# Will this change to a Trainium2 kernel pass its check?

The kernel runs 3 model parts in a row (lintf, moonenc, read2) on the 8 cores of one Trainium2 chip. It is written with Tile and Bass and kept as a source tree under src/, which a build step joins into one file. The check builds it, runs it in the instruction-level simulator with the race detector on, and compares the outputs with a reference. The source before the change passes.

## The change

~~~diff
--- a/src/lintf/mlp.py
+++ b/src/lintf/mlp.py
@@ -1,6 +1,7 @@
 from concourse import mybir
-from src.common import exchange, pipe, ready, stream, warm
+from src.common import exchange, pipe, ready, stream
 from src.lintf import config as C
+from src.read2 import table
 ACTF = mybir.ActivationFunctionType
 def up(e):
     pe, w = e.pe, e.sb("w_mup")
@@ -27,7 +28,7 @@
         eng = e.act if n else e.dve
         eng.wait_ge(e.sem("m_dn"), d + 1)
         (eng.copy(out, src) if n else eng.tensor_copy(out, src)).then_inc(e.sem(f"m_y{n}"), 1)
-def run(e, early, late, n):
+def run(e, early, late, n, units):
     s, sb = e.sem, e.sb
     done = {
         (s("m_up"), 4): [sb("h2T_a0")[:]],
@@ -47,8 +48,8 @@
             n = stream.feed(e, done, late, n)
             up(e)
             down(e)
-            warm.claim(e, done, 4)
-            warm.fill(e, 4, 8, last=True)
+            table.claim(e, done, *units, banks=[4, 5, 6, 7])
+            table.flips(e, *units, banks=[4, 5, 6, 7])
         for k in (0, 1):
             exchange.scatter(cc, sb(f"yr{k}")[:], sb(f"yT{k}")[:], "R p S c t -> S p R c t", slot=k)
     return n
--- a/src/moonenc/layer.py
+++ b/src/moonenc/layer.py
@@ -44,7 +44,7 @@
             warm.fill(e, 2, 8, last=True)
         exchange.scatter(cc, sb("m_mix_r")[:], sb("m_mixT")[:], "R p (S t) -> S p R t", block=True)
     return n
-def block(e, layer, x_name, loads, n, mid, units):
+def block(e, layer, x_name, loads, late, n, mid, units):
     s, sb, x, last = e.sem, e.sb, e.sb(x_name), layer == C.LAYERS - 1
     out = sb("m_y") if last else sb("m_x")
     got = sb("r_x") if last else sb("m_qkvT")
@@ -68,6 +68,8 @@
         with e.tc.tile_critical(name="moon_block", done=done):
             e.sp.wait_ge(s("b_o"), 1)
             n = stream.feed(e, done, loads, n)
+            e.sp.wait_ge(s("b_up"), 3)
+            n = stream.feed(e, done, late, n)
             mlp.project(e, x[:, 0:416])
             table.claim(e, done, *mid, banks=[6, 7], act_only=True)
             table.flips_on_act(e, mid[0], 0, mid[1], banks=[6, 7])
--- a/src/schedule.py
+++ b/src/schedule.py
@@ -18,15 +18,15 @@
         n = stream.section(e, lintf.residual(ins), n, "load_residual")
         n = front.run(e, [*lintf.middle(ins), *table[:2]], n)
         consts.table(e)
-        n = project.run(e, [*lintf.late(ins), *moonenc.small(ins)], n, (0, 5))
-        n = mlp.run(e, [*moonenc.up(ins, 0), *moonenc.bias(ins), *table[2:5]], [*moonenc.qkv(ins, 0), *table[5:6]], n)
+        n = project.run(e, [*lintf.late(ins), *moonenc.small(ins), *table[2:4]], n, (0, 5))
+        n = mlp.run(e, [*moonenc.up(ins, 0), *moonenc.bias(ins), *table[4:7]], [*moonenc.qkv(ins, 0), *table[7:8]], n, (5, 5))
         consts.pad(e)
-        handover.run(e, (5, 7))
+        handover.run(e, (10, 3))
         consts.moon(e)
-        n = layer.attention(e, [*moonenc.out(ins, 0), *moonenc.down(ins, 0), *table[6:10], *moonenc.qkv(ins, 1)], n, (12, 2))
-        n = layer.block(e, 0, "y0", [*moonenc.out(ins, 1), *read2.gains(ins), *table[10:12]], n, (14, 3), (17, 8))
-        n = layer.attention(e, [*moonenc.up(ins, 1), *moonenc.down(ins, 1)], n, (25, 0))
-        n = layer.block(e, 1, "m_x", [*read2.gate(ins), *read2.down(ins)], n, (25, 3), (28, 2))
+        n = layer.attention(e, [*moonenc.out(ins, 0), *moonenc.down(ins, 0), *table[8:9]], n, (13, 2))
+        n = layer.block(e, 0, "y0", [*moonenc.out(ins, 1), *moonenc.qkv(ins, 1), *read2.gains(ins), *table[9:10]], moonenc.up(ins, 1), n, (15, 3), (18, 3))
+        n = layer.attention(e, [*moonenc.down(ins, 1), *table[10:12]], n, (21, 2))
+        n = layer.block(e, 1, "m_x", [*read2.gate(ins), *read2.down(ins)], [], n, (23, 3), (26, 4))
         read2_run.before(e)
         read2_run.after(e, rows, outs)
         nc.sync.dma_start(outs[2][:, :], e.sb("r_out")[:])
~~~

## Review

The change moves table flips into the lintf MLP, adds a late feed to the moonenc block and rearranges the load lists. How does src/schedule.py order the sections, and which load lists and unit ranges does it pass before the change?

~~~text
$ cat -n src/schedule.py | sed -n '1,60p'
1	from concourse import mybir
2	from src.common import arena, consts, own, stream
3	from src.common.env import Env
4	from src.lintf import front, mlp, plan as lintf, project
5	from src.moonenc import handover, layer, plan as moonenc
6	from src.read2 import plan as read2, run as read2_run
7	def run(tc, ins, outs):
8	    e = Env(tc, ins, outs)
9	    nc, table = tc.nc, read2.table(ins)
10	    rows = [nc.dram_tensor(f"y{k}_rows", [768, outs[k].shape[1]], arena.BF) for k in (0, 1)]
11	    with nc.sbuf_tensor("arena", [128, arena.SIZE], mybir.dt.uint8), tc.manual_schedule():
12	        consts.build(e)
13	        n = stream.section(e, lintf.first(ins), 0, "load_first")
14	        n = stream.section(e, lintf.vectors(ins), n, "load_vectors", e.act)
15	        own.load(e, e.sb("x_own"), ins["lintf_x"])
16	        for name in ("cos", "sin"):
17	            own.load(e, e.sb(f"m_{name}"), ins[f"moonenc_{name}"])
18	        n = stream.section(e, lintf.residual(ins), n, "load_residual")
19	        n = front.run(e, [*lintf.middle(ins), *table[:2]], n)
20	        consts.table(e)
21	        n = project.run(e, [*lintf.late(ins), *moonenc.small(ins)], n, (0, 5))
22	        n = mlp.run(e, [*moonenc.up(ins, 0), *moonenc.bias(ins), *table[2:5]], [*moonenc.qkv(ins, 0), *table[5:6]], n)
23	        consts.pad(e)
24	        handover.run(e, (5, 7))
25	        consts.moon(e)
26	        n = layer.attention(e, [*moonenc.out(ins, 0), *moonenc.down(ins, 0), *table[6:10], *moonenc.qkv(ins, 1)], n, (12, 2))
27	        n = layer.block(e, 0, "y0", [*moonenc.out(ins, 1), *read2.gains(ins), *table[10:12]], n, (14, 3), (17, 8))
28	        n = layer.attention(e, [*moonenc.up(ins, 1), *moonenc.down(ins, 1)], n, (25, 0))
29	        n = layer.block(e, 1, "m_x", [*read2.gate(ins), *read2.down(ins)], n, (25, 3), (28, 2))
30	        read2_run.before(e)
31	        read2_run.after(e, rows, outs)
32	        nc.sync.dma_start(outs[2][:, :], e.sb("r_out")[:])
~~~

How does the feed in src/common/stream.py order loads, and what does it wait for or place?

~~~text
$ cat -n src/common/stream.py | sed -n '1,80p'
1	RING = 16
2	def feed(e, done, loads, first, queue=None):
3	    for k, (name, src, *view) in enumerate(loads, first):
4	        sem, dst = e.sem(f"ring{k % RING}"), e.sb(name)
5	        assert (sem, 16) not in done, f"{name}: more than {RING} loads in a section"
6	        done[(sem, 16)] = [dst[:]]
7	        (queue or e.sp).dma_start(view[0](dst) if view else dst[:], src).then_inc(sem, 16)
8	    return first + len(loads)
9	def section(e, loads, first, label, queue=None):
10	    done = {}
11	    with e.tc.tile_critical(name=label, done=done):
12	        return feed(e, done, loads, first, queue)
~~~

In src/common/stream.py each load takes semaphore ring{k % 16}, and a 17th in one section fails an assertion. In src/moonenc/layer.py, what stands ahead of the new wait on b_up on the SP queue?

~~~text
$ cat -n src/moonenc/layer.py | sed -n '1,80p'
1	from concourse import mybir
2	from src.common import evac, exchange, ready, stream, warm
3	from src.moonenc import attend, config as C, mlp, norm, qkv
4	from src.read2 import table
5	ACTF = mybir.ActivationFunctionType
6	def attention(e, loads, n, units):
7	    s, sb, tiles = e.sem, e.sb, C.TILES
8	    done = {
9	        (s("a_v"), 2): [], (s("a_s"), 2 * tiles): [],
10	        (s("a_max"), 3 * tiles): [e.pairs[0][:], sb("m_max")[:]],
11	        (s("a_sT"), tiles): [sb("m_qkvT")[:], sb("m_negm")[:]],
12	        (s("a_p"), tiles): [e.pairs[1][:], e.pairs[2][:]],
13	        (s("a_mix"), tiles): [sb("m_vaug")[:], *(sb(f"m_pT{k}")[:] for k in range(3))],
14	        (s("a_mixn"), 4): [sb("m_inv")[:]],
15	        (s("a_mix_tp"), 2): [sb("m_mixn")[:]],
16	        (s("a_mixT0"), 1): [sb("m_mixT")[:], e.pairs[3][:]], (s("a_mixT1"), 1): [sb("m_mixT")[:], e.pairs[3][:]],
17	        (s("a_spare"), 1): [sb("spare")[:], sb("power")[:]],
18	    }
19	    ready.touch(e, e.pe, "ident", banks=range(8))
20	    with exchange.meet(e, [sb("m_mix_r")]) as cc:
21	        with e.tc.tile_critical(name="moon_attend", done=done):
22	            e.sp.wait_ge(s("a_s"), 1)
23	            n = stream.feed(e, done, loads, n)
24	            warm.claim(e, done, 2)
25	            attend.rowmax(e, 0)
26	            attend.values(e)
27	            for j in range(tiles):
28	                if j + 1 < tiles:
29	                    attend.rowmax(e, j + 1)
30	                attend.weights(e, j)
31	                if j == 5:
32	                    attend.divide(e, 0)
33	                if j > 0:
34	                    attend.mix(e, j - 1)
35	            attend.turn(e, 0)
36	            attend.mix(e, 5)
37	            attend.divide(e, 1)
38	            warm.fill(e, 2, 3)
39	            attend.turn(e, 1)
40	            evac.table(e, ACTF.Gelu_apprx_tanh).then_inc(s("a_spare"), 1)
41	            if units[1]:
42	                table.claim(e, done, *units, banks=[0, 1])
43	                table.flips(e, *units, banks=[0, 1])
44	            warm.fill(e, 2, 8, last=True)
45	        exchange.scatter(cc, sb("m_mix_r")[:], sb("m_mixT")[:], "R p (S t) -> S p R t", block=True)
46	    return n
47	def block(e, layer, x_name, loads, n, mid, units):
48	    s, sb, x, last = e.sem, e.sb, e.sb(x_name), layer == C.LAYERS - 1
49	    out = sb("m_y") if last else sb("m_x")
50	    got = sb("r_x") if last else sb("m_qkvT")
51	    chain = 8 if last else 15
52	    done = {
53	        (s("b_o"), 1): [sb("m_mix_r")[:], sb("mw_o")[:]],
54	        (s("b_ln"), chain): [x[:], sb("m_st")[:], sb("m_mv")[:], sb("m_n")[:], sb("m_gm")[:], e.pairs[0][:]],
55	        (s("b_xb"), 1): [sb("m_bdown")[:]],
56	        (s("b_up"), 3): [sb("mw_up")[:], sb("m_h2T")[:]],
57	        (s("b_hid"), 3): [e.pairs[1][:], e.pairs[2][:]],
58	        (s("b_dn"), 1): [sb("m_hid")[:], sb("mw_down")[:]],
59	        (s("b_y"), 1): [sb("m_xb")[:], sb("m_x")[:], out[:], e.pairs[2][:]],
60	    }
61	    done[(s("b_spare"), 1)] = [sb("spare")[:], sb("power")[:]]
62	    if not last:
63	        done[(s("b_ln"), chain)] += [sb("m_x")[:], sb("m_ga")[:]]
64	        qkv.claim(e, done)
65	    ready.touch(e, e.pe, "mw_o", "mw_up", "mw_down", banks=range(8))
66	    ready.touch(e, e.dve, x_name, "m_gm")
67	    with exchange.meet(e, [got], sems=2) as cc:
68	        with e.tc.tile_critical(name="moon_block", done=done):
69	            e.sp.wait_ge(s("b_o"), 1)
70	            n = stream.feed(e, done, loads, n)
71	            mlp.project(e, x[:, 0:416])
72	            table.claim(e, done, *mid, banks=[6, 7], act_only=True)
73	            table.flips_on_act(e, mid[0], 0, mid[1], banks=[6, 7])
74	            norm.to_features(e, sb("m_x")[:], sb("m_h2T")[:104], sb("m_gm")[:, layer, :], 1, s("b_ln"), 1)
75	            mlp.carry(e, layer)
76	            warm.claim(e, done, 4)
77	            warm.fill(e, 4, 4)
78	            mlp.up(e)
79	            mlp.down(e, out[:])
80	            if not last:
~~~

Before the change src/moonenc/layer.py feeds one list after b_o reaches 1, and line 56 lists b_up 3; the change adds a second feed after b_up 3. In lines 78 to 97, does layer 0 itself read mw_qkv, which the change now loads within this same block?

~~~text
$ cat -n src/moonenc/layer.py | sed -n '76,97p'
76	            warm.claim(e, done, 4)
77	            warm.fill(e, 4, 4)
78	            mlp.up(e)
79	            mlp.down(e, out[:])
80	            if not last:
81	                warm.fill(e, 4, 10)
82	            if not last:
83	                norm.to_features(e, sb("m_x")[:], sb("m_hT")[:], sb("m_ga")[:, layer + 1, :], 1, s("b_ln"), 8)
84	                qkv.project(e, s("b_ln"), 15)
85	                qkv.rotate(e)
86	                qkv.flip(e)
87	            evac.table(e, ACTF.Exp).then_inc(s("b_spare"), 1)
88	            if units[1]:
89	                table.claim(e, done, *units, banks=[0, 1])
90	                table.flips(e, *units, banks=[0, 1])
91	            warm.fill(e, 4, 14 if last else 8, last=True)
92	        if last:
93	            for k, (lo, width) in enumerate(((0, 416), (416, 160))):
94	                exchange.gather(cc, got[:, lo : lo + width], out[0:16, 0:width], "R a f -> S (R a) f", slot=k)
95	        else:
96	            qkv.send(cc, e)
97	    return n
~~~

The block's section starts with a wait on b_o, and the block calls qkv.claim for the first layer at src/moonenc/layer.py line 64. In src/moonenc/qkv.py, who reads mw_qkv, and what does that reader wait for?

~~~text
$ cat -n src/moonenc/qkv.py | sed -n '1,51p'
1	from concourse import mybir
2	from src.common import exchange, pipe
3	from src.common.arena import BF
4	from src.moonenc import config as C
5	ALU = mybir.AluOpType
6	def project(e, chain, n):
7	    e.pe.wait_ge(chain, n)
8	    for k, bank in enumerate((4, 5, 3)):
9	        last = pipe.accumulate(e.pe, e.bank(bank, [96, 416]), [(e.sb("m_hT")[:, c, :], e.sb("mw_qkv")[:, c, k, :]) for c in range(C.KC)])
10	        if k:
11	            last.then_inc(e.sem("q_ps"), 1)
12	def rotate(e):
13	    v, s, rot, qk = e.dve, e.sem("q_rot"), e.sb("m_rot"), e.sb("m_qk")
14	    ps = e.bank(4, [96, 1024]).rearrange("p (n f) -> p n f", n=2)[:, :, 0:416].rearrange("p n (h d) -> p n h d", h=8)
15	    x = [ps[:, :, :, k : C.ROT : 2] for k in (0, 1)]
16	    cos, sin = (e.sb(n)[:].unsqueeze(1).unsqueeze(1).to_broadcast([96, 2, 8, 16]) for n in ("m_cos", "m_sin"))
17	    v.wait_ge(e.sem("q_ps"), 1)
18	    for k, (a, t) in enumerate(((x[0], cos), (x[1], sin), (x[1], cos), (x[0], sin))):
19	        last = v.tensor_tensor(rot[:, k], a, t, ALU.mult)
20	    last.then_inc(s, 1)
21	    v.wait_ge(s, 1)
22	    v.tensor_tensor(qk[:, :, :, 0 : C.ROT : 2], rot[:, 0], rot[:, 1], ALU.subtract)
23	    v.tensor_tensor(qk[:, :, :, 1 : C.ROT : 2], rot[:, 2], rot[:, 3], ALU.add).then_inc(s, 1)
24	    e.act.wait_ge(e.sem("q_ps"), 2)
25	    e.act.copy(e.sb("m_v")[:], e.bank(3, [96, 416])).then_inc(e.sem("q_cp"), 1)
26	    e.act.wait_ge(s, 1)
27	    e.act.copy(qk[:, :, :, C.ROT :], ps[:, :, :, C.ROT :]).then_inc(e.sem("q_cp"), 1)
28	def flip(e):
29	    ident, send = e.sb("ident"), e.sb("m_send")
30	    ps = [e.bank(bank, [52, 8, 96], BF) for bank in (2, 6, 7)]
31	    src = [e.sb("m_v")[:].rearrange("p (h d) -> p h d", h=8), e.sb("m_qk")[:, 0], e.sb("m_qk")[:, 1]]
32	    for k, slot in enumerate((2, 0, 1)):
33	        e.pe.wait_ge(e.sem("q_cp"), min(k + 1, 2))
34	        if k == 1:
35	            e.pe.wait_ge(e.sem("q_rot"), 2)
36	        pipe.transposes(e.pe, [(ps[k][:, h, :], src[k][:, h, :]) for h in range(8)], ident[:]).then_inc(e.sem("q_tp"), 1)
37	        eng = e.dve if k == 1 else e.act
38	        eng.wait_ge(e.sem("q_tp"), k + 1)
39	        (eng.tensor_copy if k == 1 else eng.copy)(send[:, :, slot, :], ps[k]).then_inc(e.sem(f"q_out{k % 2}"), 1)
40	def claim(e, done):
41	    s, sb = e.sem, e.sb
42	    done[(s("q_out0"), 1)] = [e.pairs[1][:]]
43	    done[(s("q_out0"), 2)] = [sb("m_send")[:], e.pairs[3][:]]
44	    done[(s("q_out1"), 1)] = [sb("m_send")[:], e.pairs[3][:]]
45	    done[(s("q_ps"), 2)] = [sb("m_hT")[:], sb("mw_qkv")[:]]
46	    done[(s("q_rot"), 2)] = [sb("m_rot")[:], sb("m_cos")[:], sb("m_sin")[:]]
47	    done[(s("q_cp"), 2)] = [e.pairs[2][:]]
48	    done[(s("q_tp"), 3)] = [sb("m_qk")[:], sb("m_v")[:], sb("ident")[:]]
49	def send(cc, e):
50	    out = e.sb("m_qkvT")[0:52].rearrange("p n (r t) -> p n r t", r=8)
51	    exchange.scatter(cc, out, e.sb("m_send")[:], "R p S n t -> S p n R t")
~~~

In src/moonenc/layer.py the block lists b_up 3 as the release of mw_up and m_h2T. In src/moonenc/mlp.py, who increments b_up, b_o and b_dn, and does the third increment of b_up come after the last read of mw_up?

~~~text
$ cat -n src/moonenc/mlp.py | sed -n '1,34p'
1	from concourse import mybir
2	from src.common import pipe
3	from src.moonenc import config as C
4	ALU, ACTF = mybir.AluOpType, mybir.ActivationFunctionType
5	def project(e, x):
6	    ps = e.bank(0, [96, 416])
7	    pipe.accumulate(e.pe, ps, [(e.sb("m_mix_r")[:, r, :], e.sb("mw_o")[:, r, :]) for r in range(8)]).then_inc(e.sem("b_o"), 1)
8	    e.dve.wait_ge(e.sem("b_o"), 1)
9	    e.dve.tensor_tensor(e.sb("m_x")[:], ps, x, ALU.add).then_inc(e.sem("b_ln"), 1)
10	    e.dve.wait_ge(e.sem("b_ln"), 1)
11	def carry(e, layer):
12	    e.pool.wait_ge(e.sem("b_ln"), 8)
13	    e.pool.tensor_tensor(e.sb("m_xb")[:], e.sb("m_x")[:], e.sb("m_bdown")[:, layer, :], ALU.add).then_inc(e.sem("b_xb"), 1)
14	def up(e):
15	    w, h = e.sb("mw_up"), e.sb("m_h2T")
16	    e.pe.wait_ge(e.sem("b_ln"), 8)
17	    for k, (lo, hi) in enumerate(((0, 5), (5, 10), (10, 13))):
18	        ps = e.bank(2 + k, [128, hi - lo, 96])
19	        for m in range(lo, hi):
20	            last = pipe.accumulate(e.pe, ps[:, m - lo, :], [(w[: 104 + (c == 3), c, m::13], h[: 104 + (c == 3), c, :]) for c in range(C.KC)])
21	        last.then_inc(e.sem("b_up"), 1)
22	        e.act.wait_ge(e.sem("b_up"), k + 1)
23	        e.act.activation(e.sb("m_hid")[:, lo:hi, :], ps, ACTF.Gelu_apprx_tanh).then_inc(e.sem("b_hid"), 1)
24	def down(e, out):
25	    ps, hid, w = e.bank(5, [96, 416]), e.sb("m_hid"), e.sb("mw_down")
26	    for m in range(C.MC):
27	        if m % 5 == 0:
28	            e.pe.wait_ge(e.sem("b_hid"), m // 5 + 1)
29	        last = e.pe.matmul(ps, hid[:, m, :], w[:, m, :], start=m == 0, stop=m == C.MC - 1)
30	    last.then_inc(e.sem("b_dn"), 1)
31	    e.dve.wait_ge(e.sem("b_dn"), 1)
32	    e.dve.wait_ge(e.sem("b_xb"), 1)
33	    e.dve.tensor_tensor(out, ps, e.sb("m_xb")[:], ALU.add).then_inc(e.sem("b_y"), 1)
34	    e.dve.wait_ge(e.sem("b_y"), 1)
~~~

The feeds of both blocks are known from src/schedule.py lines 26 to 29. In src/moonenc/plan.py, which tiles do up, out, down, qkv, bias and small load, and how many loads does each add?

~~~text
$ cat -n src/moonenc/plan.py | sed -n '1,16p'
1	def small(ins):
2	    i = {k[8:]: v for k, v in ins.items() if k.startswith("moonenc_")}
3	    return [(f"m_{n.replace('_', '')}", i[n][:, :].rearrange("l (p c) -> p l c", c=4)) for n in ("g_a", "g_m")]
4	def qkv(ins, layer):
5	    return [("mw_qkv", ins[f"moonenc_w_{n}"][layer].rearrange("(p c) e -> p c e", c=4), lambda t, k=k: t[:, :, k, :]) for k, n in enumerate("qkv")]
6	def out(ins, layer):
7	    return [("mw_o", ins["moonenc_w_o"][layer].rearrange("(r p) n -> p r n", p=52))]
8	def up(ins, layer):
9	    return [
10	        ("mw_up", ins["moonenc_w_up"][layer].rearrange("(p c) n -> p c n", c=4), lambda t: t[:104]),
11	        ("mw_up", ins["moonenc_b_up"][layer : layer + 1, :], lambda t: t[104:105, 3, :]),
12	    ]
13	def down(ins, layer):
14	    return [("mw_down", ins["moonenc_w_down"][layer].rearrange("(p m) n -> p m n", m=13))]
15	def bias(ins):
16	    return [("m_bdown", ins["moonenc_b_down"][:, :].unsqueeze(0).to_broadcast([96, 2, 416]))]
~~~

Layer 0's block reads mw_qkv itself: src/moonenc/layer.py line 84 calls qkv.project, whose PE waits on b_ln 15 alone at src/moonenc/qkv.py line 7, and src/moonenc/plan.py line 5 makes three mw_qkv loads. In src/common/env.py, how does e.sb resolve a tile, and does it attach any wait?

~~~text
$ cat -n src/common/env.py | sed -n '1,30p'
1	from src.common import arena, sems
2	class Env:
3	    def __init__(self, tc, ins, outs):
4	        self.tc, self.nc, self.ins, self.outs = tc, tc.nc, ins, outs
5	        nc = tc.nc
6	        self.pe, self.act, self.dve, self.pool, self.sp = nc.tensor, nc.scalar, nc.vector, nc.gpsimd, nc.sync
7	        self.base, self.placed, self.sems = nc.sbuf_base + 31 & ~31, {}, {}
8	        self.pairs = arena.psum(nc)
9	    def sb(self, name):
10	        if name not in self.placed:
11	            offset, shape, dtype = arena.PLAN[name]
12	            self.placed[name] = self.nc.alloc_sbuf_tensor_at(name, shape, dtype, offset=self.base + offset)
13	        return self.placed[name]
14	    def sem(self, name):
15	        name = sems.OF.get(name, name)
16	        if name not in self.sems:
17	            self.sems[name] = self.tc.alloc_semaphore(name)
18	        return self.sems[name]
19	    def bank(self, k, shape, dtype=arena.F32):
20	        pair = self.pairs[k // 2][:] if dtype is arena.F32 else self.pairs[k // 2][:].bitcast(dtype)
21	        n = 1
22	        for d in shape[1:]:
23	            n *= d
24	        flat = pair.rearrange("p b f -> p (b f)")
25	        start = (k % 2) * (flat.shape[1] // 2)
26	        ap = flat[: shape[0], start : start + n]
27	        if len(shape) == 2:
28	            return ap
29	        names = "abcd"[: len(shape) - 1]
30	        return ap.rearrange(f"p ({' '.join(names)}) -> p {' '.join(names)}", **dict(zip(names, shape[1:])))
~~~

The block's reader of mw_qkv shows a PE wait on b_ln and none on a ring semaphore. Over the whole of src/, where do the ring semaphores or any touch appear, so that a hidden wait for a load could exist?

~~~text
$ grep -rnE 'ring[{0-9]|touch|def claim|def fill|wait_ge\(.*ring' src
src/common/warm.py:1:def fill(e, bank, n, last=False):
src/common/warm.py:7:def claim(e, done, *banks):
src/common/stream.py:4:        sem, dst = e.sem(f"ring{k % RING}"), e.sb(name)
src/common/ready.py:1:def touch(e, eng, *names, banks=()):
src/moonenc/handover.py:14:    ready.touch(e, e.pe, "ident", "mw_qkv", banks=range(8))
src/moonenc/handover.py:15:    ready.touch(e, e.dve, "xb", "m_ga", "m_cos", "m_sin")
src/moonenc/layer.py:19:    ready.touch(e, e.pe, "ident", banks=range(8))
src/moonenc/layer.py:65:    ready.touch(e, e.pe, "mw_o", "mw_up", "mw_down", banks=range(8))
src/moonenc/layer.py:66:    ready.touch(e, e.dve, x_name, "m_gm")
src/moonenc/qkv.py:40:def claim(e, done):
src/read2/run.py:5:    ready.touch(e, e.pe, "ident", *(f"{t}{k}" for t in ("tabT", "tab") for k in range(12)), banks=range(8))
src/read2/run.py:9:    ready.touch(e, e.pe, "r_wd0", "r_wd1")
src/read2/run.py:10:    ready.touch(e, e.dve, "r_x", "r_go")
src/read2/run.py:21:    ready.touch(e, e.pe, "ident", banks=(0, 1))
src/read2/table.py:14:def claim(e, done, first, count, banks, act_only=False):
src/read2/table.py:30:            e.pe.wait_ge(s(f"t_ev{k % 2}"), (k - ring) // 2 + 1)
src/read2/table.py:42:            e.pe.wait_ge(s("u_ev"), k - ring + 1)
src/lintf/mlp.py:40:    ready.touch(e, e.pe, "w_mup", "w_mdown", banks=(4, 5, 6, 7))
src/lintf/mlp.py:41:    ready.touch(e, e.act, "vec2")
src/lintf/project.py:45:    p.wait_ge(e.sem(f"ring{n % stream.RING}"), 16)
src/lintf/project.py:61:    ready.touch(e, e.pe, "w_o", banks=(0, 1, 2, 3))
src/lintf/project.py:62:    ready.touch(e, e.dve, "xb")
~~~

The named hazard is mw_qkv: loaded and read in one section. Which pages of docs/ describe tile_critical and the semantics of its section, including waits between engines inside it?

~~~text
$ grep -rnE 'tile_critical|critical section' docs
(library or docs, not printed)
~~~

The docs grep pointed to docs/trainium-docs/programming-models/02-tile.md lines 118 to 140: the body is raw and no wait is added between its instructions; src/common/env.py line 15 maps semaphore names through sems.OF. In src/common/sems.py, does b_up share a semaphore with a name counted in the same section?

~~~text
$ cat -n src/common/sems.py | sed -n '1,26p'
1	SHARED = {
2	    "pe0": "in_tp o_ps m_up f_ps b_o d_ps s_l e_ps",
3	    "pe1": "in_qk_ps o_tp m_dn b_up s_t",
4	    "pe2": "in_v_ps a_s b_dn s_o",
5	    "pe3": "in_s_ps a_sT q_tp",
6	    "pe4": "in_mix a_mix q_ps",
7	    "pe5": "in_mix_tp a_mix_tp u_ps",
8	    "dve0": "in_ln o_hn f_y b_y d_y s_m e_dg",
9	    "dve1": "in_hT_v o_hT0 m_y0 s_acc e_out1",
10	    "dve5": "in_v a_mixT1",
11	    "dve2": "in_qk a_max q_out1",
12	    "dve3": "in_mixn a_mixn q_rot",
13	    "dve4": "in_hn s_sum",
14	    "act0": "in_hT_a o_hT1 m_gelu b_hid s_p e_out0",
15	    "act1": "in_elu m_y1 a_p s_al",
16	    "act5": "q_out0",
17	    "act2": "in_mixT a_mixT0 s_pT q_cp",
18	    "act4": "u_ev",
19	    "act3": "o_spare f_spare a_spare b_spare",
20	    "pool0": "in_vec o_xb",
21	    "pool1": "in_xb o_vec b_xb",
22	    "pool2": "in_rstd",
23	    "chain0": "o_ln f_ln b_ln g_n d_n e_c",
24	    "chain1": "g_h d_t",
25	}
26	OF = {name: shared for shared, names in SHARED.items() for name in names.split()}
~~~

The docs grep pointed to docs/trainium-docs/programming-models/02-tile.md line 118, which says that a section body is raw. What do lines 112 to 172 say of done, of the entry of a section, and of what happens to its semaphores between sections?

~~~text
$ cat -n docs/trainium-docs/programming-models/02-tile.md | sed -n '112,172p'
(library or docs, not printed)
~~~

The sems lines showed b_up alone on pe1 among the block's names; line 169 of the Tile page leaves the order among a body's own instructions to the kernel. The grep over src/ found one ring wait, src/lintf/project.py line 45. Does the check report the unordered mw_qkv load and read?

## Verdict

1. The change moves moonenc.qkv(ins, 1) from the attention section into layer 0's block and moves table loads, flips and the mw_up load.
2. Before, mw_qkv was loaded in an earlier section, so Tile ordered PE's read in the block behind it. Between two instructions of one section's body Tile puts no wait (02-tile.md line 118).
3. Now SP starts three mw_qkv loads after b_o 1 (layer.py lines 69 to 70), and PE reads mw_qkv in qkv.project (layer.py line 84, qkv.py line 9) after b_ln 15 alone. The one ring wait in src/ is project.py line 45; the touch at layer.py line 65 omits mw_qkv and precedes the loads. Nothing orders write and read: this likely fires.
4. mw_up: SP waits for b_up 3, raised after its last matmul (moonenc/mlp.py lines 20 to 21); b_up is alone on pe1 among the block's names. Closed.
5. SP's b_up wait: PE waits for no load inside the block, so a deadlock is unlikely; the engine of the collectives was not read. Open, light.
6. Step 3 weighs most: data race.

Forecast: data race.

## The check

~~~text
tile_stack_lintf_moonenc_read2.py: 40 modules, 1423 lines
E   concourse.bass_interp.WorkerRaceCondition: Worker process crashed during simulation: 1 (exit code 1), 2 (exit code 1), 3 (exit code 1), 4 (exit code 1), 5 (exit code 1), 6 (exit code 1), 7 (exit code 1), 8 (exit code 1)
E   Worker 1 raised bass_rust.RaceCondition: Single-core race (core 0)
E   READ(timed_kernel/mw_qkv_989) without proper synchronization with prior op WRITE(timed_kernel/mw_qkv_989) that updates ring7 to 48, but this READ only waited on ring7 >= 32. The prior op is SDMA packets on HWDGE queue of SP (qSPDynamicHW) engines 0,1,2,3,4,5,6,7,8,9,10,11,12 (#55 on engine 0).
E   Prior Instruction I-1805 :  SP DMACopy wait:S[ring0]>=48 out=[dt.bfloat16@timed_kernel/mw_qkv_989_set:[[4992, 104], [1248, 4], [1, 416]]] in=[dt.bfloat16@moonenc_w_q_set+173056:[[416, 416], [1, 1], [1, 416]]] queue=qSPDynamicHW mode=Copy oob_is_err=True cce_op=AluOpType.bypass single_packet=False ant_dge_precooked=False  update:S[ring7]+=16 layer=timed_kernel
E   Current Instruction I-1987 :  PE Matmult wait:S[chain0]>=28 out=[dt.float32@pair2_set:[[1024, 96], [1, 416]]] in=[dt.bfloat16@timed_kernel/mw_qkv_989_set:[[4992, 104], [1, 416]], dt.bfloat16@timed_kernel/m_hT_1293_set:[[384, 104], [1, 96]]] start_tensor_calc=True stop_tensor_calc=False tile_size=(128, 128) tile_position=(0, 0)  layer=timed_kernel
E   Prior WRITE AP: PhysicalAccessPattern(ap=[[4992, 104], [1248, 4], [1, 416]], offset=0, dtype=dt.bfloat16, dynamic_ap_info=None, memref='timed_kernel/mw_qkv_989', memsetref='timed_kernel/mw_qkv_989_set', shape_register=None, bass_ap=None)
E   Current READ AP: PhysicalAccessPattern(ap=[[4992, 104], [1, 416]], offset=0, dtype=dt.bfloat16, dynamic_ap_info=None, memref='timed_kernel/mw_qkv_989', memsetref='timed_kernel/mw_qkv_989_set', shape_register=None, bass_ap=None)
E   Shadow view of prior WRITE:791
E   Shadow view of current READ:970
E   Prior Instruction Traceback:
E     File "test_sim_stack_lintf_moonenc_read2.py", line 1161, in test_tile_stack_lintf_moonenc_read2
E       _rtest()
E     File "test_sim_stack_lintf_moonenc_read2.py", line 867, in test_tile_stack_lintf_moonenc_read2
E       _ret = tile_stack_lintf_moonenc_read2_kernel(tc, ins, outs)
E     File "src/main.py:7, in tile_stack_lintf_moonenc_read2_kernel
E       schedule__run(tc, ins, outs)
E     File "src/schedule.py:27, in schedule__run
E       n = moonenc_layer__block(e, 0, "y0", [*moonenc_plan__out(ins, 1), *moonenc_plan__qkv(ins, 1), *read2_plan__gains(ins), *table[9:10]], moonenc_plan__up(ins, 1), n, (15, 3), (18, 3))
E     File "src/moonenc/layer.py:70, in moonenc_layer__block
E       n = common_stream__feed(e, done, loads, n)
E     File "src/common/stream.py:7, in common_stream__feed
E       (queue or e.sp).dma_start(view[0](dst) if view else dst[:], src).then_inc(sem, 16)
E   Current Instruction Traceback:
E     File "test_sim_stack_lintf_moonenc_read2.py", line 1161, in test_tile_stack_lintf_moonenc_read2
E       _rtest()
E     File "test_sim_stack_lintf_moonenc_read2.py", line 867, in test_tile_stack_lintf_moonenc_read2
E       _ret = tile_stack_lintf_moonenc_read2_kernel(tc, ins, outs)
E     File "src/main.py:7, in tile_stack_lintf_moonenc_read2_kernel
E       schedule__run(tc, ins, outs)
E     File "src/schedule.py:27, in schedule__run
E       n = moonenc_layer__block(e, 0, "y0", [*moonenc_plan__out(ins, 1), *moonenc_plan__qkv(ins, 1), *read2_plan__gains(ins), *table[9:10]], moonenc_plan__up(ins, 1), n, (15, 3), (18, 3))
E     File "src/moonenc/layer.py:86, in moonenc_layer__block
E       moonenc_qkv__project(e, s("b_ln"), 15)
E     File "src/moonenc/qkv.py:9, in moonenc_qkv__project
E       last = common_pipe__accumulate(e.pe, e.bank(bank, [96, 416]), [(e.sb("m_hT")[:, c, :], e.sb("mw_qkv")[:, c, k, :]) for c in range(moonenc_config__KC)])
E     File "src/common/pipe.py:4, in common_pipe__accumulate
E       last = pe.matmul(out, lhsT, rhs, start=k == 0, stop=k == len(pairs) - 1)
E   caused by RuntimeError: in instruction I-1987: OpDebugInfo(OpDebugInfoData { op_name: None, tensorizer_id: None, filename: Some("tile_stack_lintf_moonenc_read2.py"), lineno: Some(250), bass_funcname: Some("common_pipe__accumulate"), kernel_name: Some("test_tile_stack_lintf_moonenc_read2:timed_kernel"), 
E   (The other workers' errors are in this exception's `raised`, and on stderr.)
1 failed
~~~

## Finding the cause

The check confirmed the unordered load: PE's READ of mw_qkv had waited on ring7 for 32, while SP's WRITE raises ring7 to 48. The traceback names src/moonenc/layer.py line 70 for the load and line 86 for the read, both in block 0. If the three loads go back to the preceding attention section, does the changed kernel pass with its other moves kept?

The message names a single-core race on mw_qkv: PE matmul I-1987 reads it with ring7 known to be 32, while SP's DMA I-1805 writes it and raises ring7 to 48. The change moved moonenc.qkv(ins, 1) in src/schedule.py from the line 26 attention list to the line 27 block list. stream.feed (src/moonenc/layer.py line 70) then starts the loads inside the same tile_critical body in which qkv.project (line 86) reads the tile. Tile orders no instruction of that body behind another one of it, and qkv.py line 7 waits for b_ln 15 alone, a chain with no load in it. While the loads stood in attention, the section before, Tile made PE's first use wait for the ring counts. The line 27 list set it off.

~~~diff
--- a/src/schedule.py
+++ b/src/schedule.py
@@ -23,8 +23,8 @@
         consts.pad(e)
         handover.run(e, (10, 3))
         consts.moon(e)
-        n = layer.attention(e, [*moonenc.out(ins, 0), *moonenc.down(ins, 0), *table[8:9]], n, (13, 2))
-        n = layer.block(e, 0, "y0", [*moonenc.out(ins, 1), *moonenc.qkv(ins, 1), *read2.gains(ins), *table[9:10]], moonenc.up(ins, 1), n, (15, 3), (18, 3))
+        n = layer.attention(e, [*moonenc.out(ins, 0), *moonenc.down(ins, 0), *table[8:9], *moonenc.qkv(ins, 1)], n, (13, 2))
+        n = layer.block(e, 0, "y0", [*moonenc.out(ins, 1), *read2.gains(ins), *table[9:10]], moonenc.up(ins, 1), n, (15, 3), (18, 3))
         n = layer.attention(e, [*moonenc.down(ins, 1), *table[10:12]], n, (21, 2))
         n = layer.block(e, 1, "m_x", [*read2.gate(ins), *read2.down(ins)], [], n, (23, 3), (26, 4))
         read2_run.before(e)
~~~

The check likely passes: mw_qkv is loaded one section before PE reads it, so Tile can add the ring wait, and handover's reads of the tile precede the loads. The table moves, the extra flips in lintf_mlp and the mw_up load after b_up 3 stay as they are.

~~~text
tile_stack_lintf_moonenc_read2.py: 40 modules, 1423 lines
Relative error of output 0 in the simulator: 3.109e-03
Relative error of output 1 in the simulator: 3.565e-03
Relative error of output 2 in the simulator: 8.569e-03
1 passed
~~~

## Why

The change moved `moonenc.qkv(ins, 1)` in `src/schedule.py` from the layer 0 attention list to the layer 0 block list. `stream.feed` then loaded `mw_qkv` on the SP queue inside the `moon_block` section whose `qkv.project` reads it on PE; the wait written ahead of that read is for `b_ln` 15 (`src/moonenc/qkv.py` line 7), not for these loads. The check raised RaceCondition: the write updates ring7 to 48, while the read had waited only on ring7 >= 32. With the three loads back in the attention list and the change's other edits kept, the check passed, which bears out their placement as the cause.

In these runs, `mw_qkv` loaded in an earlier section than its PE reader passed; loaded in the reader's own section, with no wait for that load ahead of the read, it raced.

Read before the verdict: src/schedule.py:1-60, src/common/stream.py:1-80, src/moonenc/layer.py:1-80, src/moonenc/layer.py:76-97, src/moonenc/qkv.py:1-51, src/moonenc/mlp.py:1-34, src/moonenc/plan.py:1-16, src/common/env.py:1-30, src/common/sems.py:1-26, docs/trainium-docs/programming-models/02-tile.md:112-172.
